# Will this change to a Trainium2 kernel pass its check?

The kernel runs 3 model parts in a row (pythia1b, helium, granmoe) on the 8 cores of one Trainium2 chip. It is written with Tile and Bass and kept as a source tree under src/, which a build step joins into one file. The check builds it, runs it in the instruction-level simulator with the race detector on, and compares the outputs with a reference. The source before the change passes.

## The change

~~~diff
--- a/src/granmoe/plan.py
+++ b/src/granmoe/plan.py
@@ -3,19 +3,19 @@
 from src.granmoe.config import COLUMNS, HEAD, LANES, NEW, PADDED, PAIRS, ROWS, SEQS, TILES
 SMALL = 8192
 BUFFERS = [
-    ("k_past", "w1", 49152, (ROWS, SEQS, LANES * HEAD), BF16, "down_b", "down_b"),
+    ("k_past", "act", 36864, (ROWS, SEQS, LANES * HEAD), BF16, "front", "up"),
     ("v_stage", "w3", 28672, (ROWS, SEQS, LANES * HEAD), BF16, "gate_up", "gate_up"),
     ("v_past", "w3", 16384, (NEW + 1, LANES, SEQS * HEAD), BF16, "gate_up", "decode"),
     ("g_wq", "act", 27648, (P, TILES, 2 * HEAD), BF16, "front", "up"),
     ("g_wk", "act", 29696, (P, TILES, HEAD), BF16, "front", "up"),
     ("g_wv", "act", 30720, (P, TILES, HEAD), BF16, "front", "up"),
     ("f_tmp", "act", 31744, (P, 2, TILES * HEAD), F32, "front", "up"),
-    ("g_wo", "w2", 28160, (P, 2, 1024), BF16, "gate_up", "final"),
-    ("keys_t", "act", 49152, (P, PAIRS, COLUMNS), BF16, "down_b", "decode"),
+    ("g_wo", "w2", 28672, (P, 2, 1024), BF16, "gate_up", "final"),
+    ("keys_t", "act", 49152, (P, PAIRS, COLUMNS), BF16, "up", "decode"),
     ("f_q", "act", 57984, (P, TILES, 2, 2 * HEAD), BF16, "front", "decode"),
     ("f_k", "act", 62080, (P, TILES, 2 * HEAD), BF16, "front", "decode"),
     ("f_v", "act", 64128, (P, TILES, 2 * HEAD), BF16, "front", "decode"),
-    ("recv_z", "w1", 56832, (P, 8, 256), BF16, "fold", "final"),
+    ("recv_z", "w1", 45056, (P, 8, 256), BF16, "hdown", "final"),
     ("g_trig", "const", 3264, (P, 2, 32), BF16, "front", "final"),
     ("parity", "const", 2816, (P, PAIRS, 2, 2), F32, "front", "final"),
     ("pick_new", "const", 3008, (NEW + 1, P), BF16, "front", "final"),
--- a/src/granmoe/prepare.py
+++ b/src/granmoe/prepare.py
@@ -32,6 +32,9 @@
 def repeat_keys(k):
     k.hold(k.pool, k.keys_made)
     k.keys_repeated = k.done("pool", k.pool.tensor_copy(k.a["keys_t"][:, :, PAST:], k.a["keys_t"][:, :, : COLUMNS - PAST]))
+def clear_parts(k):
+    k.hold(k.pool, k.gate_up_done, k.now("pool"))
+    k.parts_cleared = k.done("pool", k.pool.memset(k.a["recv_z"], 0.0))
 def clear_new_value(k):
     k.hold(k.pool, k.now("pool"))
     k.value_cleared = k.settle("pool", k.pool.memset(k.a["v_past"][64 : NEW + 1, LANES - 1, :], 0.0))
--- a/src/granmoe/project.py
+++ b/src/granmoe/project.py
@@ -6,7 +6,6 @@
 def by_group(ap):
     return ap.rearrange("p g (r a) -> p r a g", a=2)
 def clear(k):
-    k.pool.memset(k.a["recv_z"], 0.0)
     k.pool.memset(k.a["g_x"], 0.0)
     k.cleared = k.settle("pool", k.pool.memset(k.a["g_mix"], 0.0))
 def inputs(k, bank):
--- a/src/helium/gate_up.py
+++ b/src/helium/gate_up.py
@@ -1,13 +1,21 @@
 from src.common.kit import ACT, ALU
 from src.common.shapes import HALF, TILES, by_tile
 from src.helium.config import tile_rows
+def tile_of(k, name, d):
+    block = d // 2
+    if name == "w_gate":
+        return by_tile(k.a[name])[:, d, :], k.loaded[f"w_gate{block // 2}"]
+    if block < 5:
+        return by_tile(k.a["h_up_lo"])[:, d, :], k.loaded[f"h_up_lo{int(block > 1)}"]
+    return by_tile(k.a["h_up_hi"])[:, d - 10, :], k.loaded["h_up_hi0"]
 def product(k, name, f, bank):
-    rows, w = tile_rows(f), by_tile(k.a[name])
+    rows = tile_rows(f)
     k.bank(bank)
     out = k.a.f32(bank, rows, HALF)
     for d in range(TILES):
-        k.hold(k.pe, k.h_in_ready[d], k.loaded[f"{name}{d // 4}"])
-        last = k.pe.matmul(out, w[:, d, 128 * f : 128 * f + rows], k.a["h_in"][:, d, :], start=d == 0, stop=d == TILES - 1)
+        w, loaded = tile_of(k, name, d)
+        k.hold(k.pe, k.h_in_ready[d], loaded)
+        last = k.pe.matmul(out, w[:, 128 * f : 128 * f + rows], k.a["h_in"][:, d, :], start=d == 0, stop=d == TILES - 1)
     return k.done("pe", last)
 def join(k, f, banks, gated, upped):
     rows, slot = tile_rows(f), f % 2
--- a/src/helium/load.py
+++ b/src/helium/load.py
@@ -1,8 +1,17 @@
 from src.common.shapes import rows_by_block
 from src.helium.config import HID_TILES, tile_rows
-def gate_or_up(k, source, to):
-    w = rows_by_block(k.ins["helium_" + source], 8)
-    return [(f"{to}{i}", k.a[to][:, 2 * i : 2 * i + 2, :], w[:, 2 * i : 2 * i + 2, :]) for i in range(4)]
+def _blocks(k, source, to, first, *counts):
+    w, loads, at = rows_by_block(k.ins["helium_" + source], 8), [], 0
+    for n, count in enumerate(counts):
+        loads.append((f"{to}{n}", k.a[to][:, at : at + count, :], w[:, first + at : first + at + count, :]))
+        at += count
+    return loads
+def gate(k):
+    return _blocks(k, "w_gate", "w_gate", 0, 2, 2, 2, 2)
+def up_low(k):
+    return _blocks(k, "w_up", "h_up_lo", 0, 2, 3)
+def up_high(k):
+    return _blocks(k, "w_up", "h_up_hi", 5, 3)
 def down(k):
     w, last = k.ins["helium_w_down"], HID_TILES - 1
     parts = [(f"h_down{n}", k.a["h_down"][:, 3 * n : 3 * n + 3, :], w[384 * n : 384 * n + 384, :].rearrange("(f p) d -> p f d", p=128)) for n in range(2)]
--- a/src/helium/plan.py
+++ b/src/helium/plan.py
@@ -3,8 +3,9 @@
 from src.helium.config import HIDDEN
 BUFFERS = [
     ("w_gate", "w1", 0, (P, 8, 2 * HIDDEN), BF16, "attend", "gate_up"),
-    ("h_down", "w1", 28160, (P, 7, 2048), BF16, "down_a", "hdown"),
-    ("h_up", "w2", 0, (P, 8, 2 * HIDDEN), BF16, "down_b", "gate_up"),
+    ("h_up_lo", "w1", 28160, (P, 5, 2 * HIDDEN), BF16, "attend", "gate_up"),
+    ("h_up_hi", "w1", 49152, (P, 3, 2 * HIDDEN), BF16, "down_a", "gate_up"),
+    ("h_down", "w2", 0, (P, 7, 2048), BF16, "down_a", "hdown"),
     ("h_sq", "act", 21504, (P, 8, 2, HALF), BF16, "gate_up", "gate_up"),
     ("h_in", "act", 27648, (P, TILES, HALF), BF16, "gate_up", "gate_up"),
     ("h_hid", "act", 0, (P, 7, HALF), BF16, "gate_up", "hdown"),
--- a/src/pythia1b/mlp.py
+++ b/src/pythia1b/mlp.py
@@ -1,28 +1,31 @@
 from src.common.kit import ACT
-from src.common.shapes import HALF, P, T, TILES, by_tile
+from src.common.shapes import HALF, P, TILES, by_tile
 from src.pythia1b.config import HID_TILES, LANES
 from src.pythia1b.plan import B_UP
-def up(k, f, bank):
+def tokens_of(half):
+    return slice(half * HALF, (half + 1) * HALF)
+def up(k, f, half, bank):
     w = by_tile(k.a["w_up"], LANES)
     k.bank(bank)
-    out = k.a.f32(bank, P, T)
+    out = k.a.f32(bank, P, HALF)
     for d in range(TILES):
         k.hold(k.pe, k.loaded[f"w_up{d // 4}"], k.h_m_ready[d])
         cols = w[:, d, :].rearrange("p (q g) -> p g q", g=HID_TILES)[:, f, :]
-        last = k.pe.matmul(out, cols, k.a["h_m"][:, d, :], start=d == 0, stop=d == TILES - 1)
+        last = k.pe.matmul(out, cols, k.a["h_m"][:, d, tokens_of(half)], start=d == 0, stop=d == TILES - 1)
     return k.done("pe", last)
-def gelu(k, f, bank, filled):
+def gelu(k, f, half, bank, filled):
     k.hold(k.act, filled)
-    out, bias = k.a.f32(bank, P, T), k.a["bias"][:, B_UP + f : B_UP + f + 1]
-    k.hid_ready[f] = k.done("act", k.act.activation(k.a["hid"][:, f, :], out, ACT.Gelu_apprx_tanh, bias=bias, scale=1.0))
-    k.release(bank, k.hid_ready[f])
+    out, bias = k.a.f32(bank, P, HALF), k.a["bias"][:, B_UP + f : B_UP + f + 1]
+    hid = k.a["hid"][:, f, tokens_of(half)]
+    k.hid_ready[half, f] = k.done("act", k.act.activation(hid, out, ACT.Gelu_apprx_tanh, bias=bias, scale=1.0))
+    k.release(bank, k.hid_ready[half, f])
 def down(k, d, half, bank):
     i, j = divmod(d, 2)
     k.bank(bank)
     out = k.a.f32(bank, P, HALF)
-    tokens = slice(half * HALF, (half + 1) * HALF)
-    parts = [("w_o", k.mixed, k.a["w_o"][:, e, :], k.a["mix_t"][:, e, tokens]) for e in range(2)]
-    parts += [(f"w_down{f // 2}", k.hid_ready[f], k.a["w_down"][:, f, :], k.a["hid"][:, f, tokens]) for f in range(HID_TILES)]
+    parts = [("w_o", k.mixed, k.a["w_o"][:, e, :], k.a["mix_t"][:, e, tokens_of(half)]) for e in range(2)]
+    for f in range(HID_TILES):
+        parts.append((f"w_down{f // 2}", k.hid_ready[half, f], k.a["w_down"][:, f, :], k.a["hid"][:, f, tokens_of(half)]))
     for n, (name, ready, w, moving) in enumerate(parts):
         k.hold(k.pe, k.loaded[name], ready)
         cols = w.rearrange("p (i q j) -> p i j q", i=8, j=2)[:, i, j, :]
--- a/src/pythia1b/prompt.py
+++ b/src/pythia1b/prompt.py
@@ -1,12 +1,12 @@
 from src.common import vectors
 from src.common.shapes import P
 from src.pythia1b import attend, mlp, norm, project, rope, spread
-UP_BANKS = (6, 1, 2, 3, 0, 1, 2, 3)
+UP_BANKS = (6, 1, 0, 2, 3, 4, 1, 0)
 def warm(k, count, bank=0):
     for _ in range(count):
         k.pe.matmul(k.a.f32(bank, P, P), k.a["ident"], k.a["ones"], start=True, stop=True)
 def front(k):
-    k.h_a_ready, k.h_m_ready, k.hid_ready, k.turned = [None] * 16, [None] * 16, [None] * 8, []
+    k.h_a_ready, k.h_m_ready, k.hid_ready, k.turned = [None] * 16, [None] * 16, {}, []
     vectors.widen_biases(k)
     k.act.preload_act_table_set("natural_log_exp_and_others")
     warm(k, 40)
@@ -35,30 +35,34 @@
     k.k_filled = k.done("pe", last)
     project.evacuate(k)
 def attention_and_up(k):
-    filled = [mlp.up(k, 0, 6)]
+    def up(f):
+        filled[f] = mlp.up(k, f, 1, UP_BANKS[f])
+    filled = {}
+    up(0)
+    up(1)
     rope.tables(k)
     swapped = [rope.swap(k, name, bank, made[0]) for name, bank, made in (("q_t", 2, k.q_made), ("k_t", 3, k.k_made))]
     for name, bank, mark in (("q_t", 2, swapped[0]), ("k_t", 3, swapped[1])):
         k.turned.append(rope.turn(k, name, bank, mark))
-    filled.append(mlp.up(k, 1, 1))
+    up(2)
+    up(3)
     banks = (4, 5, 7)
     scored = [attend.scores(k, n, banks[n]) for n in range(3)]
     powers = [attend.softmax(k, n, banks[n], scored[n]) for n in range(3)]
     divided = [attend.divide(k, n, powers[n]) for n in range(3)]
     k.act.preload_act_table_set("gelu_apprx_tanh_and_others")
     k.softmax_done = divided[-1]
-    filled.append(mlp.up(k, 2, 2))
-    for f in range(3):
-        mlp.gelu(k, f, UP_BANKS[f], filled[f])
-    copied = [attend.transpose(k, m, (4, 5, 7)[m], divided[-1]) for m in range(3)]
-    filled.append(mlp.up(k, 3, 3))
-    mlp.gelu(k, 3, 3, filled[3])
+    up(4)
+    up(5)
+    for f in range(6):
+        mlp.gelu(k, f, 1, UP_BANKS[f], filled[f])
+    copied = [attend.transpose(k, m, (5, 7, 6)[m], divided[-1]) for m in range(3)]
+    up(6)
+    up(7)
     for e in range(2):
-        attend.mix(k, e, 4 + e, copied[-1])
-    for f in range(4, 8):
-        filled.append(mlp.up(k, f, UP_BANKS[f]))
-        mlp.gelu(k, f, UP_BANKS[f], filled[f])
-    k.up_done = filled[-1]
+        attend.mix(k, e, 2 + e, copied[-1])
+    for f in (6, 7):
+        mlp.gelu(k, f, 1, UP_BANKS[f], filled[f])
 def down_second_half(k):
     for d in range(16):
         bank = 4 + d % 4
--- a/src/pythia1b/second.py
+++ b/src/pythia1b/second.py
@@ -2,16 +2,19 @@
 from src.granmoe import prepare
 from src.pythia1b import mlp
 BEFORE = 6
-KEY_BANKS = (4, 5, 6, 7)
+KEY_BANKS = (5, 6, 7, 0)
 def turn_keys(k):
     transposed = [prepare.transpose_keys(k, group, bank) for group, bank in enumerate(KEY_BANKS)]
     for group, bank in enumerate(KEY_BANKS):
         prepare.keep_keys(k, group, bank, transposed[group])
-def down_first_half(k, tiles):
-    for d in tiles:
+def up_first_half(k, tiles):
+    for f in tiles:
+        mlp.gelu(k, f, 0, f % 4, mlp.up(k, f, 0, f % 4))
+    k.up_done = k.now("pe")
+def down_first_half(k):
+    for d in range(16):
         bank = d % 4
         mlp.keep_part(k, d, "send_a", bank, mlp.down(k, d, 0, bank))
-def close(k):
     k.parts_a = (k.now("act"), k.now("dve"))
     k.down_a_done = k.now("pe")
     k.piece_b = rows_from_tiles(k, "own_b", "piece_b", 6, *k.folded_b)
--- a/src/schedule.py
+++ b/src/schedule.py
@@ -32,28 +32,32 @@
     store.decoded(k)
 def layer_one(k):
     vectors.load_gains(k)
-    k.stream.feed(load.prompt(k) + load.projections(k) + load.up(k))
+    k.stream.feed(load.prompt(k))
+    projections = load.projections(k)
+    k.stream.feed(projections[:1], k.loaded["x0"])
+    k.stream.feed(projections[1:2], k.loaded["x1"])
+    k.stream.feed(projections[2:] + load.up(k))
     vectors.load_rest(k)
-    k.stream.feed(load.out(k) + g_load.projections(k))
+    k.stream.feed(load.out(k) + g_load.projections(k) + g_load.past(k, "k_past", "k_past"))
     prompt.front(k)
     prompt.projections(k)
-    k.stream.feed(h_load.gate_or_up(k, "w_gate", "w_gate"), k.k_filled)
+    k.stream.feed(h_load.gate(k) + h_load.up_low(k), k.k_filled)
     prompt.attention_and_up(k)
     k.hold(k.pool, k.softmax_done)
     prepare.fold_weights(k)
-    exchange.signal(k, "ready", k.now("pool"))
-    k.stream.feed(g_load.past(k, "k_past", "k_past") + h_load.gate_or_up(k, "w_up", "h_up"), k.up_done)
+    second.turn_keys(k)
+    exchange.signal(k, "ready", k.now("pool"), k.keys_read)
     prompt.down_second_half(k)
     exchange.scatter_parts(k, "part_b", "send_b", "recv_b", *k.parts_b, arrival(k, "ready"))
-    second.turn_keys(k)
-    second.down_first_half(k, range(second.BEFORE))
+    second.up_first_half(k, range(second.BEFORE))
     k.folded_b = finish.fold_on_pe(k, 1, "recv_b", "own_b", 4, arrival(k, "part_b"))
     exchange.gather(k, "y", exchange.flat(k.a["own_b"]), k.a["recv_y"], *k.folded_b)
-    second.down_first_half(k, range(second.BEFORE, 16))
-    second.close(k)
+    second.up_first_half(k, range(second.BEFORE, 8))
+    k.stream.feed(h_load.up_high(k), arrival(k, "y"), exchange.sent(k, "y"), k.up_done)
+    second.down_first_half(k)
     exchange.scatter_parts(k, "part_a", "send_a", "recv_a", *k.parts_a)
-    quiet = [mark(k, name) for name in ("part_b", "y", "part_a") for mark in (arrival, exchange.sent)]
-    k.stream.feed(h_load.down(k) + g_load.past(k, "v_past", "v_stage") + g_load.output(k), *quiet, k.down_a_done)
+    quiet = (arrival(k, "part_a"), exchange.sent(k, "part_a"))
+    k.stream.feed(h_load.down(k) + g_load.past(k, "v_past", "v_stage") + g_load.output(k), *quiet)
 def layer_two(k):
     k.hold(k.pool, k.down_a_done)
     project.clear(k)
@@ -64,9 +68,10 @@
     rows_b = exchange.rows_job(k, "rows_b", "piece_b", "rows_b", k.piece_b, arrival(k, "part_a"))
     rows_a = exchange.rows_job(k, "rows_a", "piece_a", "rows_a", k.piece_a)
     exchange.to_root(k, [rows_b, rows_a])
+    prepare.clear_parts(k)
     k.shared = {}
     h_body.down_tiles(k, range(8))
-    exchange.gather(k, "x", k.a["send_x"], k.a["recv_x"], *k.shared.values(), arrival(k, "gated"))
+    exchange.gather(k, "x", k.a["send_x"], k.a["recv_x"], *k.shared.values(), arrival(k, "gated"), k.parts_cleared)
     prepare.sort_values(k, 1)
     h_body.down_tiles(k, range(8, 16, 2))
     exchange.scatter_lane(k, "part_h0", "send_h", 0, "recv_h0", *k.parts_h)
~~~

## Review

The diff gives k_past, recv_z, g_wo and h_down new places in w1, w2 and act, splits h_up in two, and changes the phases of some buffers, among them k_past and recv_z. This grep looks for buffer tuples in w1, w2, w3, act and const over src. Which other buffers share those bytes, and over which phases?

~~~text
$ grep -rnE '"(w1|w2|w3|act|const)", |PHASES|"down_b"|"hdown"' src
src/common/kit.py:19:    def open(self, name, ends=("pe", "act", "dve")):
src/common/arena.py:6:PHASES = ("front", "qk", "attend", "up", "down_b", "down_a", "fold", "gate_up", "hdown", "decode", "final")
src/common/arena.py:15:        self.span = range(PHASES.index(first), PHASES.index(last) + 1)
src/common/order.py:2:ENGINES = ("pe", "act", "dve", "pool", "sp")
src/common/consts.py:9:    ("ident", "const", 1856, (P, P), BF16, "front", "final"),
src/common/consts.py:10:    ("ones", "const", 2112, (P, P), BF16, "front", "final"),
src/common/consts.py:11:    ("causal", "const", 2368, (P, P), BF16, "front", "final"),
src/common/consts.py:12:    ("turn", "const", 2624, (64, 64), BF16, "front", "final"),
src/common/consts.py:13:    ("eps", "const", 2752, (P, 1), F32, "front", "final"),
src/common/consts.py:14:    ("eps_ln", "const", 2784, (P, 1), F32, "front", "final"),
src/common/vectors.py:40:    k.gains_made = k.done("act", last)
src/common/norms.py:10:    k.settle("act", k.act.activation(out, total, ACT.Ln, bias=eps, scale=1.0 / width))
src/common/norms.py:11:    return k.done("act", k.act.activation(out, out, ACT.Exp, scale=-0.5))
src/common/norms.py:13:    k.settle("act", k.act.activation(junk, rows, ACT.Identity, accum_out=sums[:, 0:1]))
src/common/norms.py:14:    k.settle("act", k.act.mul(sums[:, 1:2], sums[:, 0:1], -1.0 / rows.shape[-1]))
src/common/norms.py:16:    return k.done("act", k.act.activation(junk, rows, ACT.Square, bias=sums[:, 1:2], accum_out=sums[:, 2:3]))
src/pythia1b/spread.py:26:        k.h_m_ready[d] = k.done("act", k.act.activation(k.a["h_m"][:, d, :], out[:, d % 2, :], ACT.Identity, bias=bias, scale=gain))
src/pythia1b/mlp.py:17:    k.hid_ready[f] = k.done("act", k.act.activation(k.a["hid"][:, f, :], out, ACT.Gelu_apprx_tanh, bias=bias, scale=1.0))
src/pythia1b/mlp.py:38:        kept = k.done("act", k.act.copy(k.a[send][:, d, :], out))
src/pythia1b/project.py:30:        k.q_made[e] = k.done("act", k.act.activation(k.a["q_t"][:, e, :], k.a.f32(Q_BANK + e, P, T), ACT.Identity, bias=bias, scale=1.0))
src/pythia1b/project.py:37:    k.v_ready = k.done("act", k.act.copy(k.a["v_r"][:, 2, :], k.a.f32(1, P, OWN)))
src/pythia1b/rope.py:14:    k.tables_made = k.done("act", k.act.copy(k.a["rope_tab"], out))
src/pythia1b/plan.py:4:    ("x", "w1", 0, (P, 3, 2048), BF16, "front", "front"),
src/pythia1b/plan.py:5:    ("w_v", "w1", 12288, (P, 2, 2048), BF16, "front", "qk"),
src/pythia1b/plan.py:6:    ("w_q", "w1", 20480, (P, 2, 2048), BF16, "front", "qk"),
src/pythia1b/plan.py:7:    ("w_k", "w1", 28672, (P, 2, 2048), BF16, "front", "qk"),
src/pythia1b/plan.py:8:    ("h_a", "w1", 36864, (P, TILES, T), BF16, "front", "qk"),
src/pythia1b/plan.py:9:    ("h_m", "w1", 49152, (P, TILES, T), BF16, "front", "up"),
src/pythia1b/plan.py:10:    ("w_up", "w2", 0, (P, 2, 8192), BF16, "front", "up"),
src/pythia1b/plan.py:11:    ("w_o", "w3", 0, (P, 2, 2048), BF16, "front", "down_a"),
src/pythia1b/plan.py:12:    ("w_down", "w3", 8192, (P, 8, 2048), BF16, "front", "down_a"),
src/pythia1b/plan.py:13:    ("hid", "act", 0, (P, 8, T), BF16, "attend", "down_a"),
src/pythia1b/plan.py:14:    ("q_t", "act", 6144, (P, 2, T), BF16, "qk", "attend"),
src/pythia1b/plan.py:15:    ("k_t", "act", 7680, (P, 2, T), BF16, "qk", "attend"),
src/pythia1b/plan.py:16:    ("junk", "act", 12288, (P, 2048), BF16, "front", "front"),
src/pythia1b/plan.py:17:    ("v_r", "act", 13824, (P, 3, OWN), BF16, "qk", "attend"),
src/pythia1b/plan.py:18:    ("probs", "act", 11520, (P, 3, T), BF16, "attend", "attend"),
src/pythia1b/plan.py:19:    ("probs_t", "act", 9216, (P, 3, T), BF16, "attend", "attend"),
src/pythia1b/plan.py:20:    ("mix_t", "act", 15360, (P, 2, T), BF16, "attend", "down_a"),
src/pythia1b/plan.py:21:    ("rope_tab", "act", 16896, (64, 2, T), BF16, "front", "attend"),
(122 lines in all)
~~~

The output showed the phase order in src/common/arena.py:6 and the first rows of src/pythia1b/plan.py, among them h_m at w1 49152 and w_up at w2 0, but was cut at 40 of 122 lines. Narrowed to w1, w2, w3 and act tuples ending at up or later: which buffers lie beside the moved ones?

~~~text
$ grep -rnE '", "(w[123]|act)", [0-9]+, .*"(up|down_b|down_a|fold|gate_up|hdown|decode|final)"\)' src
src/pythia1b/plan.py:9:    ("h_m", "w1", 49152, (P, TILES, T), BF16, "front", "up"),
src/pythia1b/plan.py:10:    ("w_up", "w2", 0, (P, 2, 8192), BF16, "front", "up"),
src/pythia1b/plan.py:11:    ("w_o", "w3", 0, (P, 2, 2048), BF16, "front", "down_a"),
src/pythia1b/plan.py:12:    ("w_down", "w3", 8192, (P, 8, 2048), BF16, "front", "down_a"),
src/pythia1b/plan.py:13:    ("hid", "act", 0, (P, 8, T), BF16, "attend", "down_a"),
src/pythia1b/plan.py:20:    ("mix_t", "act", 15360, (P, 2, T), BF16, "attend", "down_a"),
src/pythia1b/plan.py:23:    ("send_b", "act", 21504, (P, TILES, HALF), BF16, "down_b", "fold"),
src/pythia1b/plan.py:24:    ("recv_b", "act", 27648, (P, 8, 2 * HALF), BF16, "down_b", "fold"),
src/pythia1b/plan.py:25:    ("send_a", "act", 6144, (P, TILES, HALF), BF16, "down_a", "gate_up"),
src/pythia1b/plan.py:26:    ("recv_a", "act", 33792, (P, 8, 2 * HALF), BF16, "down_b", "gate_up"),
src/pythia1b/plan.py:27:    ("own_b", "act", 12288, (P, 2, HALF), BF16, "fold", "hdown"),
src/pythia1b/plan.py:28:    ("own_a", "act", 13440, (P, 2, HALF), BF16, "fold", "gate_up"),
src/pythia1b/plan.py:29:    ("fold_tmp", "act", 20480, (P, HALF), F32, "fold", "gate_up"),
src/pythia1b/plan.py:30:    ("recv_y", "act", 39936, (P, 8, 2 * HALF), BF16, "down_b", "decode"),
src/pythia1b/plan.py:31:    ("piece_b", "act", 16896, (96, 2, OWN), BF16, "fold", "gate_up"),
src/pythia1b/plan.py:32:    ("piece_a", "act", 17920, (96, 2, OWN), BF16, "fold", "gate_up"),
src/pythia1b/plan.py:33:    ("x_own", "act", 66176, (96, 4, OWN), BF16, "front", "gate_up"),
src/pythia1b/plan.py:34:    ("rows_b", "w3", 0, (96, 2, 2048), BF16, "fold", "gate_up"),
src/pythia1b/plan.py:35:    ("rows_a", "w3", 8192, (96, 2, 2048), BF16, "fold", "gate_up"),
src/granmoe/plan.py:6:    ("k_past", "w1", 49152, (ROWS, SEQS, LANES * HEAD), BF16, "down_b", "down_b"),
src/granmoe/plan.py:7:    ("v_stage", "w3", 28672, (ROWS, SEQS, LANES * HEAD), BF16, "gate_up", "gate_up"),
src/granmoe/plan.py:8:    ("v_past", "w3", 16384, (NEW + 1, LANES, SEQS * HEAD), BF16, "gate_up", "decode"),
src/granmoe/plan.py:9:    ("g_wq", "act", 27648, (P, TILES, 2 * HEAD), BF16, "front", "up"),
src/granmoe/plan.py:10:    ("g_wk", "act", 29696, (P, TILES, HEAD), BF16, "front", "up"),
src/granmoe/plan.py:11:    ("g_wv", "act", 30720, (P, TILES, HEAD), BF16, "front", "up"),
src/granmoe/plan.py:12:    ("f_tmp", "act", 31744, (P, 2, TILES * HEAD), F32, "front", "up"),
src/granmoe/plan.py:13:    ("g_wo", "w2", 28160, (P, 2, 1024), BF16, "gate_up", "final"),
src/granmoe/plan.py:14:    ("keys_t", "act", 49152, (P, PAIRS, COLUMNS), BF16, "down_b", "decode"),
src/granmoe/plan.py:15:    ("f_q", "act", 57984, (P, TILES, 2, 2 * HEAD), BF16, "front", "decode"),
src/granmoe/plan.py:16:    ("f_k", "act", 62080, (P, TILES, 2 * HEAD), BF16, "front", "decode"),
src/granmoe/plan.py:17:    ("f_v", "act", 64128, (P, TILES, 2 * HEAD), BF16, "front", "decode"),
src/granmoe/plan.py:18:    ("recv_z", "w1", 56832, (P, 8, 256), BF16, "fold", "final"),
src/helium/plan.py:5:    ("w_gate", "w1", 0, (P, 8, 2 * HIDDEN), BF16, "attend", "gate_up"),
src/helium/plan.py:6:    ("h_down", "w1", 28160, (P, 7, 2048), BF16, "down_a", "hdown"),
src/helium/plan.py:7:    ("h_up", "w2", 0, (P, 8, 2 * HIDDEN), BF16, "down_b", "gate_up"),
src/helium/plan.py:8:    ("h_sq", "act", 21504, (P, 8, 2, HALF), BF16, "gate_up", "gate_up"),
src/helium/plan.py:9:    ("h_in", "act", 27648, (P, TILES, HALF), BF16, "gate_up", "gate_up"),
src/helium/plan.py:10:    ("h_hid", "act", 0, (P, 7, HALF), BF16, "gate_up", "hdown"),
src/helium/plan.py:11:    ("h_root", "act", 2688, (P, HALF), F32, "gate_up", "gate_up"),
src/helium/plan.py:12:    ("h_tmp0", "act", 3456, (P, 2, HALF), F32, "gate_up", "gate_up"),
(49 lines in all)
~~~

Set against the rows of both listings, the diff puts h_up_lo over bytes of w_k and h_a, k_past over bytes of recv_a and recv_y, and the start of recv_z inside h_up_lo's range, with phases meant to separate them; the second list was cut at 40 of 49. The diff now passes waits to k.stream.feed: how does src/common/stream.py order and count loads?

~~~text
$ cat -n src/common/stream.py | sed -n '1,60p'
1	from src.common.order import Count
2	SLOTS = 8
3	class Stream:
4	    def __init__(self, k):
5	        self.k, self.next = k, 0
6	        self.slots = [Count(k, f"stream_{n}", step=16) for n in range(SLOTS)]
7	    def load(self, name, out, in_, *after):
8	        k, slot = self.k, self.slots[self.next % SLOTS]
9	        self.next += 1
10	        for mark in after:
11	            k.hold(k.sp, mark)
12	        if slot.value:
13	            k.hold(k.sp, slot.now())
14	        k.loaded[name] = slot.mark(k.sp.dma_start(out=out, in_=in_))
15	        return k.loaded[name]
16	    def marks(self, name):
17	        return [mark for part, mark in self.k.loaded.items() if part.rstrip("0123456789") == name]
18	    def feed(self, loads, *after):
19	        for name, out, in_ in loads:
20	            self.load(name, out, in_, *after)
~~~

src/common/stream.py:6-15 showed eight slots with 16-step counts, waits held on k.sp before each load, and a wait on the slot's previous load before reuse. In the diff h_up_hi waits on arrival y and sent y, and the ready signal gains k.keys_read. Who issues and counts these in src/common/exchange.py?

~~~text
$ cat -n src/common/exchange.py | sed -n '1,80p'
1	from concourse.libnrt import PhysicalAddress
2	from concourse.replica_groups import get_dma_mask_from_physical, logical_to_physical_core_id
3	from src.common.order import Mark
4	from src.common.shapes import CORES, OWN
5	NODE_CORES = 128
6	class Port:
7	    def __init__(self, k, name):
8	        self.arrived, self.sent = (k.tc.alloc_semaphore(f"{kind}_{name}") for kind in ("arrived", "sent"))
9	        self.total, self.to_root = 0, False
10	def _open(k, name, after):
11	    port = k.ports[name] = Port(k, name)
12	    k.hold(k.pool, *after)
13	    return port
14	def _send(k, name, out, in_, after, **pattern):
15	    port = _open(k, name, after)
16	    inst = k.pool.remote_dma_broadcast_einops(out, in_, port.arrived, port.sent, **pattern)
17	    port.total = inst.ins.remote_sem_inc()
18	def to_root(k, jobs):
19	    ports = [Port(k, name) for name, _, _ in jobs]
20	    for arm in k.pool.switch_core_id(n=NODE_CORES):
21	        rank = arm.logical % CORES
22	        root = PhysicalAddress.from_phys(logical_to_physical_core_id(arm.logical - rank))
23	        mask = get_dma_mask_from_physical(arm.pa.phys, root.phys)
24	        for port, (_, transfers, after) in zip(ports, jobs):
25	            for mark in after:
26	                k.pool.wait_ge(mark.sem, mark.value)
27	            for to, source in transfers:
28	                k.pool.remote_dma(to(rank), source, port.arrived, port.sent, root.pnc, root.rid, mask)
29	            if rank:
30	                k.pool.sem_inc(port.arrived, sum(_engines(r) for r in range(CORES)) * len(transfers))
31	        for port, (_, transfers, _) in zip(ports, jobs):
32	            k.pool.wait_ge(port.sent, _engines(rank) * len(transfers))
33	        assert mask.bit_count() == _engines(rank)
34	    for port, (name, transfers, _) in zip(ports, jobs):
35	        port.total = sum(_engines(r) for r in range(CORES)) * len(transfers)
36	        port.to_root = True
37	        k.ports[name] = port
38	def all_sent(k):
39	    for name, port in k.ports.items():
40	        if not port.to_root:
41	            k.hold(k.pool, sent(k, name))
42	def _engines(rank):
43	    return 16 if rank < CORES // 2 else 8
44	def arrival(k, name):
45	    return Mark(k.ports[name].arrived, k.ports[name].total, None)
46	def sent(k, name):
47	    return Mark(k.ports[name].sent, k.pool.remote_dma_broadcast_local_sem_inc, None)
48	def signal(k, name, *after):
49	    port = _open(k, name, after)
50	    inst = k.pool.remote_sem_update_broadcast(port.arrived, port.sent)
51	    port.total = inst.ins.remote_sem_inc()
52	def flat(ap):
53	    return ap.rearrange("p a b -> p (a b)")
54	def scatter_parts(k, name, send, recv, *after):
55	    _send(k, name, k.a[recv], flat(k.a[send]), after, rearrange="R p (S f) -> S p R f")
56	def scatter_lane(k, name, send, lane, recv, *after):
57	    tiles = k.a[send].rearrange("p (i j) t -> p j i t", j=2)[:, lane]
58	    _send(k, name, k.a[recv], tiles, after, rearrange="R p S t -> S p R t")
59	def gather(k, name, mine, every, *after):
60	    _send(k, name, every, mine, after, repeat="R p f -> S p R f")
61	def rows_job(k, name, piece, rows, *after):
62	    def half(n):
63	        return lambda rank: k.a[rows][:, n, rank * OWN : (rank + 1) * OWN]
64	    return name, [(half(n), k.a[piece][:, n, :]) for n in range(2)], after
~~~

src/common/exchange.py:10-17 and 48-51 showed sends and signals issued on k.pool after k.hold on their marks; arrival waits for the port's total, sent for a local count. The diff takes banks 0 to 7 in new orders and lets h_up_lo load after k.k_filled. Which lines in src/pythia1b take or release banks or hold an engine?

~~~text
$ grep -rnE 'k\.bank\(|release\(|hold\(|preload_act|k_filled|_BANK|bank = |^def (tables|swap|turn|scores|softmax|divide|transpose|mix|up|keep_part)' src/pythia1b
src/pythia1b/norm.py:6:    k.hold(k.dve, *marks)
src/pythia1b/norm.py:11:    k.hold(k.dve, k.loaded["x0"])
src/pythia1b/norm.py:13:    k.hold(k.act, first)
src/pythia1b/norm.py:16:    k.hold(k.act, k.loaded["x1"])
src/pythia1b/norm.py:19:    k.hold(k.dve, k.loaded["x2"])
src/pythia1b/norm.py:21:    k.hold(k.act, third)
src/pythia1b/norm.py:23:    k.hold(k.act, squared)
src/pythia1b/spread.py:8:def transpose(k, n, pair):
src/pythia1b/spread.py:9:    k.hold(k.pe, k.normed[n])
src/pythia1b/spread.py:11:        k.bank(bank_of(pair))
src/pythia1b/spread.py:19:    k.hold(k.dve, filled, k.gains_made)
src/pythia1b/spread.py:23:    k.hold(k.act, k.h_a_ready[2 * pair + 1])
src/pythia1b/spread.py:27:    k.release(bank_of(pair), k.h_m_ready[2 * pair + 1])
src/pythia1b/mlp.py:5:def up(k, f, bank):
src/pythia1b/mlp.py:7:    k.bank(bank)
src/pythia1b/mlp.py:10:        k.hold(k.pe, k.loaded[f"w_up{d // 4}"], k.h_m_ready[d])
src/pythia1b/mlp.py:15:    k.hold(k.act, filled)
src/pythia1b/mlp.py:18:    k.release(bank, k.hid_ready[f])
src/pythia1b/mlp.py:21:    k.bank(bank)
src/pythia1b/mlp.py:27:        k.hold(k.pe, k.loaded[name], ready)
src/pythia1b/mlp.py:31:def keep_part(k, d, send, bank, filled):
src/pythia1b/mlp.py:34:        k.hold(k.dve, filled)
src/pythia1b/mlp.py:37:        k.hold(k.act, filled)
src/pythia1b/mlp.py:39:    k.release(bank, kept)
src/pythia1b/project.py:5:Q_BANK, K_BANK = 2, 4
src/pythia1b/project.py:9:        k.bank(0)
src/pythia1b/project.py:10:        k.bank(1)
src/pythia1b/project.py:11:    k.hold(k.pe, k.h_a_ready[d], k.loaded[f"w_v{d // 8}"])
src/pythia1b/project.py:18:    k.hold(k.pe, k.loaded[f"{name}{d // 8}"])
src/pythia1b/project.py:21:            k.bank(bank + e)
src/pythia1b/project.py:26:    k.hold(k.act, k.q_filled, k.biases_made)
src/pythia1b/project.py:27:    k.hold(k.dve, k.k_filled, k.biases_made)
src/pythia1b/project.py:30:        k.q_made[e] = k.done("act", k.act.activation(k.a["q_t"][:, e, :], k.a.f32(Q_BANK + e, P, T), ACT.Identity, bias=bias, scale=1.0))
src/pythia1b/project.py:31:        k.release(Q_BANK + e, k.q_made[e])
src/pythia1b/project.py:33:        k.k_made[e] = k.done("dve", k.dve.tensor_scalar(k.a["k_t"][:, e, :], k.a.f32(K_BANK + e, P, T), bias, None, ALU.add))
src/pythia1b/project.py:34:        k.release(K_BANK + e, k.k_made[e])
src/pythia1b/project.py:35:    k.hold(k.act, k.v_filled)
src/pythia1b/project.py:38:    k.release(0, k.v_ready)
src/pythia1b/project.py:39:    k.release(1, k.v_ready)
src/pythia1b/rope.py:4:def tables(k):
(96 lines in all)
~~~

The rows showed src/pythia1b/project.py:9-39 with banks 0 and 1 for v, 2 and 4 upward for q and k, but the list was cut at src/pythia1b/rope.py:4, so the banks of rope.py and attend.py stay open. Who sets and waits on the marks the diff leans on: gate_up_done, keys_read, cleared, up_done, and who touches recv_z, k_past and keys_t?

~~~text
$ grep -rnE 'gate_up_done|keys_read|keys_made|keys_repeated|k\.cleared|recv_z|up_done|hid_ready|"gated"|"x"|k_past|"keys_t"|down_a_done|softmax_done|signal\(' src
src/main.py:17:        "granmoe_k_past": HEADS, "granmoe_v_past": HEADS,
src/schedule.py:18:        section.finish("w_o w_down", k.down_a_done)
src/schedule.py:19:        section.finish("x w_v w_q w_k h_a h_m", k.up_done)
src/schedule.py:20:        section.finish("w_gate", k.gate_up_done)
src/schedule.py:42:    k.hold(k.pool, k.softmax_done)
src/schedule.py:44:    exchange.signal(k, "ready", k.now("pool"))
src/schedule.py:45:    k.stream.feed(g_load.past(k, "k_past", "k_past") + h_load.gate_or_up(k, "w_up", "h_up"), k.up_done)
src/schedule.py:56:    k.stream.feed(h_load.down(k) + g_load.past(k, "v_past", "v_stage") + g_load.output(k), *quiet, k.down_a_done)
src/schedule.py:58:    k.hold(k.pool, k.down_a_done)
src/schedule.py:63:    exchange.signal(k, "gated", k.gate_up_done, k.piece_a)
src/schedule.py:69:    exchange.gather(k, "x", k.a["send_x"], k.a["recv_x"], *k.shared.values(), arrival(k, "gated"))
src/schedule.py:79:    z = ("z", [(lambda rank: k.a["recv_z"][:, rank, :], k.a["g_part"])], (k.part_z,))
src/common/exchange.py:48:def signal(k, name, *after):
src/pythia1b/norm.py:5:    x, root = k.a["x"][:, n, :], k.a["norm_scale"][:, n : n + 1]
src/pythia1b/norm.py:9:    x, stats, moments, sums = k.a["x"], k.a["stats"], k.a["moments"], k.a["act_sums"]
src/pythia1b/spread.py:13:    x = k.a["x"][:, n, :].rearrange("p (i q j) -> p i j q", i=2, j=LANES)
src/pythia1b/mlp.py:17:    k.hid_ready[f] = k.done("act", k.act.activation(k.a["hid"][:, f, :], out, ACT.Gelu_apprx_tanh, bias=bias, scale=1.0))
src/pythia1b/mlp.py:18:    k.release(bank, k.hid_ready[f])
src/pythia1b/mlp.py:25:    parts += [(f"w_down{f // 2}", k.hid_ready[f], k.a["w_down"][:, f, :], k.a["hid"][:, f, tokens]) for f in range(HID_TILES)]
src/pythia1b/plan.py:4:    ("x", "w1", 0, (P, 3, 2048), BF16, "front", "front"),
src/pythia1b/prompt.py:9:    k.h_a_ready, k.h_m_ready, k.hid_ready, k.turned = [None] * 16, [None] * 16, [None] * 8, []
src/pythia1b/prompt.py:49:    k.softmax_done = divided[-1]
src/pythia1b/prompt.py:61:    k.up_done = filled[-1]
src/pythia1b/load.py:5:    return [(f"x{n}", k.a["x"][:, n, :], x[:, n, :]) for n in range(3)]
src/pythia1b/second.py:16:    k.down_a_done = k.now("pe")
src/granmoe/project.py:9:    k.pool.memset(k.a["recv_z"], 0.0)
src/granmoe/project.py:11:    k.cleared = k.settle("pool", k.pool.memset(k.a["g_mix"], 0.0))
src/granmoe/project.py:17:    k.hold(k.pe, arrival(k, "x"))
src/granmoe/project.py:21:    k.hold(k.dve, k.done("pe", last), k.cleared)
src/granmoe/project.py:50:    k.hold(k.dve, k.keys_repeated)
src/granmoe/project.py:53:    k.key_ready = k.done("dve", k.dve.tensor_tensor(k.a["keys_t"][:, :, PAST], k.a["g_ktmp"][:, :, 0], k.a["g_ktmp"][:, :, 1], ALU.add))
src/granmoe/plan.py:6:    ("k_past", "w1", 49152, (ROWS, SEQS, LANES * HEAD), BF16, "down_b", "down_b"),
src/granmoe/plan.py:14:    ("keys_t", "act", 49152, (P, PAIRS, COLUMNS), BF16, "down_b", "decode"),
src/granmoe/plan.py:18:    ("recv_z", "w1", 56832, (P, 8, 256), BF16, "fold", "final"),
src/granmoe/finish.py:20:        last = k.pe.matmul(out, k.a["ident"], k.a["recv_z"][:, r, :], start=r == 0, stop=r == CORES - 1)
src/granmoe/prepare.py:16:    k.hold(k.pe, k.loaded["k_past"])
src/granmoe/prepare.py:22:                keys = k.a["k_past"][:, b, HEAD * lane : HEAD * (lane + 1)]
src/granmoe/prepare.py:25:    k.keys_read = k.done("pe", last)
src/granmoe/prepare.py:26:    return k.keys_read
src/granmoe/prepare.py:29:    pairs = k.a["keys_t"][:, group * GROUP : (group + 1) * GROUP, :PAST]
(46 lines in all)
~~~

src/common/exchange.py's to_root sends z (src/schedule.py:79); src/granmoe/finish.py:20 reads recv_z on k.pe; src/granmoe/project.py:17 holds k.pe on arrival x, and keys_read is set at src/granmoe/prepare.py:25. src/schedule.py:18-20 names up_done in section.finish. In what order do engines run layers one and two there?

~~~text
$ cat -n src/schedule.py | sed -n '8,87p'
8	from src.helium import load as h_load
9	from src.pythia1b import finish, load, prompt, second
10	def run(k):
11	    with k.open("constants", ends=("pool",)):
12	        consts.emit(k)
13	        prepare.constants(k)
14	    with k.open("stack") as section:
15	        layer_one(k)
16	        layer_two(k)
17	        layer_three(k)
18	        section.finish("w_o w_down", k.down_a_done)
19	        section.finish("x w_v w_q w_k h_a h_m", k.up_done)
20	        section.finish("w_gate", k.gate_up_done)
21	        section.finish("g_wq g_wk g_wv f_tmp bias_raw", k.now("pool"))
22	        k.hold(k.sp, arrival(k, "part_h1"))
23	        store.rows_landed(k, section, "rows_b", "rows_b")
24	        store.rows_landed(k, section, "rows_a", "rows_a")
25	    store.prompt_rows(k, 1, "rows_b")
26	    store.prompt_rows(k, 0, "rows_a")
27	    with k.open("final") as section:
28	        store.rows_landed(k, section, "rows_h", "rows_h")
29	        g_finish.fold(k, 1)
30	        exchange.all_sent(k)
31	    store.helium_rows(k)
32	    store.decoded(k)
33	def layer_one(k):
34	    vectors.load_gains(k)
35	    k.stream.feed(load.prompt(k) + load.projections(k) + load.up(k))
36	    vectors.load_rest(k)
37	    k.stream.feed(load.out(k) + g_load.projections(k))
38	    prompt.front(k)
39	    prompt.projections(k)
40	    k.stream.feed(h_load.gate_or_up(k, "w_gate", "w_gate"), k.k_filled)
41	    prompt.attention_and_up(k)
42	    k.hold(k.pool, k.softmax_done)
43	    prepare.fold_weights(k)
44	    exchange.signal(k, "ready", k.now("pool"))
45	    k.stream.feed(g_load.past(k, "k_past", "k_past") + h_load.gate_or_up(k, "w_up", "h_up"), k.up_done)
46	    prompt.down_second_half(k)
47	    exchange.scatter_parts(k, "part_b", "send_b", "recv_b", *k.parts_b, arrival(k, "ready"))
48	    second.turn_keys(k)
49	    second.down_first_half(k, range(second.BEFORE))
50	    k.folded_b = finish.fold_on_pe(k, 1, "recv_b", "own_b", 4, arrival(k, "part_b"))
51	    exchange.gather(k, "y", exchange.flat(k.a["own_b"]), k.a["recv_y"], *k.folded_b)
52	    second.down_first_half(k, range(second.BEFORE, 16))
53	    second.close(k)
54	    exchange.scatter_parts(k, "part_a", "send_a", "recv_a", *k.parts_a)
55	    quiet = [mark(k, name) for name in ("part_b", "y", "part_a") for mark in (arrival, exchange.sent)]
56	    k.stream.feed(h_load.down(k) + g_load.past(k, "v_past", "v_stage") + g_load.output(k), *quiet, k.down_a_done)
57	def layer_two(k):
58	    k.hold(k.pool, k.down_a_done)
59	    project.clear(k)
60	    prepare.clear_new_value(k)
61	    prepare.repeat_keys(k)
62	    h_body.gate_and_up(k)
63	    exchange.signal(k, "gated", k.gate_up_done, k.piece_a)
64	    rows_b = exchange.rows_job(k, "rows_b", "piece_b", "rows_b", k.piece_b, arrival(k, "part_a"))
65	    rows_a = exchange.rows_job(k, "rows_a", "piece_a", "rows_a", k.piece_a)
66	    exchange.to_root(k, [rows_b, rows_a])
67	    k.shared = {}
68	    h_body.down_tiles(k, range(8))
69	    exchange.gather(k, "x", k.a["send_x"], k.a["recv_x"], *k.shared.values(), arrival(k, "gated"))
70	    prepare.sort_values(k, 1)
71	    h_body.down_tiles(k, range(8, 16, 2))
72	    exchange.scatter_lane(k, "part_h0", "send_h", 0, "recv_h0", *k.parts_h)
73	    prepare.sort_values(k, 2)
74	    h_body.down_tiles(k, range(9, 16, 2))
75	    prepare.sort_values(k, 3)
76	    exchange.scatter_lane(k, "part_h1", "send_h", 1, "recv_h1", *k.parts_h)
77	def layer_three(k):
78	    g_body.decode(k)
79	    z = ("z", [(lambda rank: k.a["recv_z"][:, rank, :], k.a["g_part"])], (k.part_z,))
80	    exchange.to_root(k, [z, exchange.rows_job(k, "rows_h", "piece_h", "rows_h", k.piece_h)])
~~~

src/schedule.py:38-44 showed front, projections, attention, fold_weights, then ready; lines 63-69 put gated ahead of to_root and x. The new UP_BANKS give f=1 bank 1 before rope.tables and f=2 bank 0, with banks of rope and attend still unread. Which banks do tables, swap, scores, transpose and mix take and release, and where does bias_raw lie?

~~~text
$ grep -rnE '^def (tables|swap|turn|scores|softmax|divide|transpose|mix)|k\.bank\(|release\(|k\.a\.(f32|bf16)\(([0-9]|bank,)|"bias|"(act|const)", [0-9]+, .*"(front|qk|attend)"\)' src/pythia1b
src/pythia1b/spread.py:8:def transpose(k, n, pair):
src/pythia1b/spread.py:11:        k.bank(bank_of(pair))
src/pythia1b/spread.py:27:    k.release(bank_of(pair), k.h_m_ready[2 * pair + 1])
src/pythia1b/mlp.py:7:    k.bank(bank)
src/pythia1b/mlp.py:8:    out = k.a.f32(bank, P, T)
src/pythia1b/mlp.py:16:    out, bias = k.a.f32(bank, P, T), k.a["bias"][:, B_UP + f : B_UP + f + 1]
src/pythia1b/mlp.py:18:    k.release(bank, k.hid_ready[f])
src/pythia1b/mlp.py:21:    k.bank(bank)
src/pythia1b/mlp.py:22:    out = k.a.f32(bank, P, HALF)
src/pythia1b/mlp.py:32:    out = k.a.f32(bank, P, HALF)
src/pythia1b/mlp.py:39:    k.release(bank, kept)
src/pythia1b/project.py:9:        k.bank(0)
src/pythia1b/project.py:10:        k.bank(1)
src/pythia1b/project.py:12:    pair, single = k.a.f32(0, P, 2, OWN), k.a.f32(1, P, OWN)
src/pythia1b/project.py:21:            k.bank(bank + e)
src/pythia1b/project.py:29:        bias = k.a["bias"][:, B_Q + e : B_Q + e + 1]
src/pythia1b/project.py:31:        k.release(Q_BANK + e, k.q_made[e])
src/pythia1b/project.py:32:        bias = k.a["bias"][:, B_K + e : B_K + e + 1]
src/pythia1b/project.py:34:        k.release(K_BANK + e, k.k_made[e])
src/pythia1b/project.py:36:    k.act.copy(k.a["v_r"][:, 0:2, :], k.a.f32(0, P, 2, OWN))
src/pythia1b/project.py:37:    k.v_ready = k.done("act", k.act.copy(k.a["v_r"][:, 2, :], k.a.f32(1, P, OWN)))
src/pythia1b/project.py:38:    k.release(0, k.v_ready)
src/pythia1b/project.py:39:    k.release(1, k.v_ready)
src/pythia1b/rope.py:4:def tables(k):
src/pythia1b/rope.py:5:    k.bank(0)
src/pythia1b/rope.py:7:    out = k.a.bf16(0, 64, 2, T)
src/pythia1b/rope.py:15:    k.release(0, k.tables_made)
src/pythia1b/rope.py:16:def swap(k, name, bank, ready):
src/pythia1b/rope.py:17:    k.bank(bank)
src/pythia1b/rope.py:19:    return k.done("pe", k.pe.matmul(k.a.f32(bank, 64, T), k.a["turn"], k.a[name][0:64, 0, :], start=True, stop=True))
src/pythia1b/rope.py:20:def turn(k, name, bank, swapped):
src/pythia1b/rope.py:24:    read = k.done("dve", k.dve.tensor_tensor(tmp[:, 1, :], k.a.f32(bank, 64, T), tab[:, 1, :], ALU.mult))
src/pythia1b/rope.py:25:    k.release(bank, read)
src/pythia1b/plan.py:14:    ("q_t", "act", 6144, (P, 2, T), BF16, "qk", "attend"),
src/pythia1b/plan.py:15:    ("k_t", "act", 7680, (P, 2, T), BF16, "qk", "attend"),
src/pythia1b/plan.py:16:    ("junk", "act", 12288, (P, 2048), BF16, "front", "front"),
src/pythia1b/plan.py:17:    ("v_r", "act", 13824, (P, 3, OWN), BF16, "qk", "attend"),
src/pythia1b/plan.py:18:    ("probs", "act", 11520, (P, 3, T), BF16, "attend", "attend"),
src/pythia1b/plan.py:19:    ("probs_t", "act", 9216, (P, 3, T), BF16, "attend", "attend"),
src/pythia1b/plan.py:21:    ("rope_tab", "act", 16896, (64, 2, T), BF16, "front", "attend"),
(78 lines in all)
~~~

src/pythia1b/rope.py:5-15 puts tables on bank 0 with a release, swap takes its argument, and src/pythia1b/project.py:38-39 releases 0 and 1; attend.py and bias_raw were cut off. First-half gelu reads k.a bias (src/pythia1b/mlp.py:16) later than before. In src/pythia1b/plan.py, where do bias and bias_raw lie, and what else sits in act 36864 to 57984?

~~~text
$ cat -n src/pythia1b/plan.py | sed -n '1,60p'
1	from src.common.arena import BF16, F32
2	from src.common.shapes import HALF, OWN, P, T, TILES
3	BUFFERS = [
4	    ("x", "w1", 0, (P, 3, 2048), BF16, "front", "front"),
5	    ("w_v", "w1", 12288, (P, 2, 2048), BF16, "front", "qk"),
6	    ("w_q", "w1", 20480, (P, 2, 2048), BF16, "front", "qk"),
7	    ("w_k", "w1", 28672, (P, 2, 2048), BF16, "front", "qk"),
8	    ("h_a", "w1", 36864, (P, TILES, T), BF16, "front", "qk"),
9	    ("h_m", "w1", 49152, (P, TILES, T), BF16, "front", "up"),
10	    ("w_up", "w2", 0, (P, 2, 8192), BF16, "front", "up"),
11	    ("w_o", "w3", 0, (P, 2, 2048), BF16, "front", "down_a"),
12	    ("w_down", "w3", 8192, (P, 8, 2048), BF16, "front", "down_a"),
13	    ("hid", "act", 0, (P, 8, T), BF16, "attend", "down_a"),
14	    ("q_t", "act", 6144, (P, 2, T), BF16, "qk", "attend"),
15	    ("k_t", "act", 7680, (P, 2, T), BF16, "qk", "attend"),
16	    ("junk", "act", 12288, (P, 2048), BF16, "front", "front"),
17	    ("v_r", "act", 13824, (P, 3, OWN), BF16, "qk", "attend"),
18	    ("probs", "act", 11520, (P, 3, T), BF16, "attend", "attend"),
19	    ("probs_t", "act", 9216, (P, 3, T), BF16, "attend", "attend"),
20	    ("mix_t", "act", 15360, (P, 2, T), BF16, "attend", "down_a"),
21	    ("rope_tab", "act", 16896, (64, 2, T), BF16, "front", "attend"),
22	    ("rope_tmp", "act", 18432, (64, 2, T), F32, "qk", "attend"),
23	    ("send_b", "act", 21504, (P, TILES, HALF), BF16, "down_b", "fold"),
24	    ("recv_b", "act", 27648, (P, 8, 2 * HALF), BF16, "down_b", "fold"),
25	    ("send_a", "act", 6144, (P, TILES, HALF), BF16, "down_a", "gate_up"),
26	    ("recv_a", "act", 33792, (P, 8, 2 * HALF), BF16, "down_b", "gate_up"),
27	    ("own_b", "act", 12288, (P, 2, HALF), BF16, "fold", "hdown"),
28	    ("own_a", "act", 13440, (P, 2, HALF), BF16, "fold", "gate_up"),
29	    ("fold_tmp", "act", 20480, (P, HALF), F32, "fold", "gate_up"),
30	    ("recv_y", "act", 39936, (P, 8, 2 * HALF), BF16, "down_b", "decode"),
31	    ("piece_b", "act", 16896, (96, 2, OWN), BF16, "fold", "gate_up"),
32	    ("piece_a", "act", 17920, (96, 2, OWN), BF16, "fold", "gate_up"),
33	    ("x_own", "act", 66176, (96, 4, OWN), BF16, "front", "gate_up"),
34	    ("rows_b", "w3", 0, (96, 2, 2048), BF16, "fold", "gate_up"),
35	    ("rows_a", "w3", 8192, (96, 2, 2048), BF16, "fold", "gate_up"),
36	    ("gains", "const", 0, (P, 88), F32, "front", "final"),
37	    ("rows_ln", "const", 4096, (8, 1024), BF16, "front", "front"),
38	    ("rows_rms", "const", 6144, (12, OWN), BF16, "front", "front"),
39	    ("bias_raw", "const", 864, (P, 20), BF16, "front", "final"),
40	    ("bias", "const", 928, (P, 20), F32, "front", "final"),
41	    ("stats", "const", 1024, (P, 2, 4, 6), F32, "front", "front"),
42	    ("moments", "const", 1312, (P, 2, 2), F32, "front", "front"),
43	    ("norm_scale", "const", 1344, (P, 3), F32, "front", "front"),
44	    ("act_sums", "const", 1376, (P, 4), F32, "front", "front"),
45	    ("row_max", "const", 1408, (P, 3, 2), F32, "front", "attend"),
46	    ("row_sum", "const", 1440, (P, 3, 2), F32, "front", "attend"),
47	    ("trig_raw", "const", 1472, (P, 3, 2, 32), BF16, "front", "front"),
48	]
49	GAIN_A, BIAS_A, GAIN_M, BIAS_M, GAIN_H, GAIN_G = 0, 16, 32, 48, 64, 80
50	B_Q, B_K, B_V, B_UP, B_O, B_DOWN, B_OUT = 0, 2, 4, 6, 14, 16, 18
~~~

src/pythia1b/plan.py:24-30 and 39-40 answered: bias and bias_raw sit in const to final, and act 36864 to 57984 there holds recv_a and recv_y from down_b on. h_down now takes w2 0 to 28672 through hdown, and the helium rows after line 12 were cut. Does any other w1, w2 or w3 buffer lie there, and does arena.py assert on overlap?

~~~text
$ grep -rnE '", "w[123]", |"act", (3[3-9]|4|5)[0-9]{3,4},|assert |raise |gate_up_done =|keys_made =|def (bank|release|hold|finish)\(' src
src/common/kit.py:21:    def hold(self, engine, *marks):
src/common/kit.py:31:    def bank(self, number):
src/common/kit.py:34:    def release(self, number, *marks):
src/common/arena.py:16:        assert offset % 32 == 0 and offset + self.bytes <= ZONES[zone][1], f"{name}: does not fit its zone"
src/common/arena.py:27:                assert new.name not in self.buffers, f"{new.name}: placed twice"
src/common/arena.py:29:                    assert not new.clashes(old), f"{new.name} and {old.name} share bytes in one phase"
src/common/order.py:22:    def finish(self, names, *marks):
src/common/order.py:27:        assert k.section is None
src/common/order.py:57:                assert mark.section == self.name, f"{name}: finished at a mark of section {mark.section}"
src/common/order.py:63:def hold(k, engine, marks):
src/common/order.py:67:        assert mark.section in (None, k.section.name), f"a mark of section {mark.section} is waited for in {k.section.name}"
src/common/exchange.py:33:        assert mask.bit_count() == _engines(rank)
src/pythia1b/plan.py:4:    ("x", "w1", 0, (P, 3, 2048), BF16, "front", "front"),
src/pythia1b/plan.py:5:    ("w_v", "w1", 12288, (P, 2, 2048), BF16, "front", "qk"),
src/pythia1b/plan.py:6:    ("w_q", "w1", 20480, (P, 2, 2048), BF16, "front", "qk"),
src/pythia1b/plan.py:7:    ("w_k", "w1", 28672, (P, 2, 2048), BF16, "front", "qk"),
src/pythia1b/plan.py:8:    ("h_a", "w1", 36864, (P, TILES, T), BF16, "front", "qk"),
src/pythia1b/plan.py:9:    ("h_m", "w1", 49152, (P, TILES, T), BF16, "front", "up"),
src/pythia1b/plan.py:10:    ("w_up", "w2", 0, (P, 2, 8192), BF16, "front", "up"),
src/pythia1b/plan.py:11:    ("w_o", "w3", 0, (P, 2, 2048), BF16, "front", "down_a"),
src/pythia1b/plan.py:12:    ("w_down", "w3", 8192, (P, 8, 2048), BF16, "front", "down_a"),
src/pythia1b/plan.py:26:    ("recv_a", "act", 33792, (P, 8, 2 * HALF), BF16, "down_b", "gate_up"),
src/pythia1b/plan.py:30:    ("recv_y", "act", 39936, (P, 8, 2 * HALF), BF16, "down_b", "decode"),
src/pythia1b/plan.py:34:    ("rows_b", "w3", 0, (96, 2, 2048), BF16, "fold", "gate_up"),
src/pythia1b/plan.py:35:    ("rows_a", "w3", 8192, (96, 2, 2048), BF16, "fold", "gate_up"),
src/granmoe/plan.py:6:    ("k_past", "w1", 49152, (ROWS, SEQS, LANES * HEAD), BF16, "down_b", "down_b"),
src/granmoe/plan.py:7:    ("v_stage", "w3", 28672, (ROWS, SEQS, LANES * HEAD), BF16, "gate_up", "gate_up"),
src/granmoe/plan.py:8:    ("v_past", "w3", 16384, (NEW + 1, LANES, SEQS * HEAD), BF16, "gate_up", "decode"),
src/granmoe/plan.py:13:    ("g_wo", "w2", 28160, (P, 2, 1024), BF16, "gate_up", "final"),
src/granmoe/plan.py:14:    ("keys_t", "act", 49152, (P, PAIRS, COLUMNS), BF16, "down_b", "decode"),
src/granmoe/plan.py:15:    ("f_q", "act", 57984, (P, TILES, 2, 2 * HEAD), BF16, "front", "decode"),
src/granmoe/plan.py:18:    ("recv_z", "w1", 56832, (P, 8, 256), BF16, "fold", "final"),
src/granmoe/plan.py:23:    ("g_sq", "w1", SMALL + 512, (P, TILES, SEQS), BF16, "hdown", "decode"),
src/granmoe/plan.py:24:    ("g_root", "w1", SMALL + 896, (P, SEQS), F32, "hdown", "decode"),
src/granmoe/plan.py:25:    ("g_mask", "w1", SMALL + 992, (P, PAIRS, 2, 2), F32, "hdown", "decode"),
src/granmoe/plan.py:26:    ("g_q", "w1", SMALL + 1184, (P, PAIRS, 2, 2), BF16, "hdown", "decode"),
src/granmoe/plan.py:27:    ("g_ktmp", "w1", SMALL + 1280, (P, PAIRS, 2), F32, "hdown", "decode"),
src/granmoe/plan.py:28:    ("g_v", "w1", SMALL + 1376, (P, SEQS), F32, "hdown", "decode"),
src/granmoe/plan.py:29:    ("g_top", "w1", SMALL + 1472, (P, 2, 48), F32, "hdown", "decode"),
src/granmoe/plan.py:30:    ("g_diff", "w1", SMALL + 1856, (P, LANES, 48), F32, "hdown", "decode"),
(53 lines in all)
~~~

src/common/arena.py:29 asserts when two buffers clash in one phase; src/granmoe/plan.py:23-30 puts g_sq to g_diff in w1 from SMALL on at hdown, under recv_z; rows after line 30 and the helium rows were cut. Do any remaining w1 or w2 rows, or gate_up_done's definition and keep_keys' engine, decide against the new places of h_down, g_wo and recv_z?

~~~text
$ grep -rnE '", "w[12]", .*"(down_a|fold|gate_up|hdown|decode|final)", "|gate_up_done = |keys_made = |\("(rows_h|send_h|send_x|recv_x|recv_h0|recv_h1|g_x|g_mix)", "' src
src/granmoe/plan.py:13:    ("g_wo", "w2", 28160, (P, 2, 1024), BF16, "gate_up", "final"),
src/granmoe/plan.py:18:    ("recv_z", "w1", 56832, (P, 8, 256), BF16, "fold", "final"),
src/granmoe/plan.py:22:    ("g_x", "const", 3392, (P, TILES, PADDED), BF16, "gate_up", "decode"),
src/granmoe/plan.py:23:    ("g_sq", "w1", SMALL + 512, (P, TILES, SEQS), BF16, "hdown", "decode"),
src/granmoe/plan.py:24:    ("g_root", "w1", SMALL + 896, (P, SEQS), F32, "hdown", "decode"),
src/granmoe/plan.py:25:    ("g_mask", "w1", SMALL + 992, (P, PAIRS, 2, 2), F32, "hdown", "decode"),
src/granmoe/plan.py:26:    ("g_q", "w1", SMALL + 1184, (P, PAIRS, 2, 2), BF16, "hdown", "decode"),
src/granmoe/plan.py:27:    ("g_ktmp", "w1", SMALL + 1280, (P, PAIRS, 2), F32, "hdown", "decode"),
src/granmoe/plan.py:28:    ("g_v", "w1", SMALL + 1376, (P, SEQS), F32, "hdown", "decode"),
src/granmoe/plan.py:29:    ("g_top", "w1", SMALL + 1472, (P, 2, 48), F32, "hdown", "decode"),
src/granmoe/plan.py:30:    ("g_diff", "w1", SMALL + 1856, (P, LANES, 48), F32, "hdown", "decode"),
src/granmoe/plan.py:31:    ("g_p", "w1", SMALL + 2624, (P, LANES, 48), BF16, "hdown", "decode"),
src/granmoe/plan.py:32:    ("g_tmp", "w1", SMALL + 3008, (P, 3, 48), F32, "hdown", "decode"),
src/granmoe/plan.py:33:    ("g_mix", "const", 3904, (P, 16, 2, 2), BF16, "gate_up", "decode"),
src/granmoe/plan.py:34:    ("g_part", "w1", SMALL + 3584, (P, 256), BF16, "hdown", "decode"),
src/granmoe/plan.py:35:    ("g_rows", "w1", SMALL + 4096, (P, 256), F32, "hdown", "final"),
src/granmoe/plan.py:36:    ("g_out", "w1", SMALL + 5120, (P, 256), BF16, "hdown", "final"),
src/granmoe/prepare.py:30:    k.keys_made = k.done("dve", k.dve.tensor_copy(pairs, k.a.bf16(bank, P, GROUP, PAST)))
src/helium/body.py:32:    k.gate_up_done = k.now("pe")
src/helium/plan.py:6:    ("h_down", "w1", 28160, (P, 7, 2048), BF16, "down_a", "hdown"),
src/helium/plan.py:14:    ("send_h", "act", 21504, (P, TILES, HALF), BF16, "hdown", "decode"),
src/helium/plan.py:15:    ("send_x", "act", 69760, (P, 192), BF16, "hdown", "decode"),
src/helium/plan.py:16:    ("recv_h0", "act", 27648, (P, 8, HALF), BF16, "hdown", "decode"),
src/helium/plan.py:17:    ("recv_h1", "act", 30720, (P, 8, HALF), BF16, "hdown", "decode"),
src/helium/plan.py:18:    ("recv_x", "act", 33792, (P, 8, 192), BF16, "hdown", "decode"),
src/helium/plan.py:21:    ("rows_h", "w1", 0, (96, 2, 2048), BF16, "hdown", "final"),
~~~

The rows put rows_h, g_rows and g_out low in w1, clear of recv_z; src/helium/body.py:32 sets gate_up_done as now on pe. The diff sends up f=5 to bank 4, a score bank, without waiting on divided. Does src/pythia1b/attend.py release each score bank after its last reader?

~~~text
$ cat -n src/pythia1b/attend.py | sed -n '1,70p'
1	from concourse import mybir
2	from src.common.kit import ACT, ALU
3	from src.common.shapes import P, T
4	from src.pythia1b.config import ROWS, SCORE_SCALE
5	from src.pythia1b.plan import B_V
6	def scores(k, n, bank):
7	    keys = P * (n + 1)
8	    k.bank(bank)
9	    k.hold(k.pe, *k.turned, k.q_made[1], k.k_made[1])
10	    out = k.a.f32(bank, P, T)[:, :keys]
11	    for e in range(2):
12	        k.pe.matmul(out, k.a["q_t"][:, e, n * P : keys], k.a["k_t"][:, e, :keys], start=e == 0, stop=False)
13	    return k.done("pe", k.pe.matmul(out[:, n * P : keys], k.a["ident"], k.a["causal"], start=False, stop=True))
14	def softmax(k, n, bank, scored):
15	    keys = P * (n + 1)
16	    s = k.a.f32(bank, P, T)[:, :keys]
17	    top, total, p = k.a["row_max"][:, n, :], k.a["row_sum"][:, n, :], k.a["probs"][:, n, :keys]
18	    k.hold(k.dve, scored)
19	    k.settle("dve", k.dve.tensor_reduce(top[:, 0:1], s, axis=mybir.AxisListType.X, op=ALU.max))
20	    k.hold(k.act, k.done("dve", k.dve.tensor_scalar(top[:, 1:2], top[:, 0:1], -SCORE_SCALE, None, ALU.mult)))
21	    powers = k.done("act", k.act.activation(p, s, ACT.Exp, bias=top[:, 1:2], scale=SCORE_SCALE, accum_out=total[:, 0:1]))
22	    k.release(bank, powers)
23	    return powers
24	def divide(k, n, powers):
25	    keys = P * (n + 1)
26	    total, p = k.a["row_sum"][:, n, :], k.a["probs"][:, n, :keys]
27	    k.hold(k.dve, powers)
28	    k.settle("dve", k.dve.reciprocal(total[:, 1:2], total[:, 0:1]))
29	    return k.done("dve", k.dve.tensor_scalar(p, p, total[:, 1:2], None, ALU.mult))
30	def transpose(k, m, bank, divided):
31	    k.bank(bank)
32	    k.hold(k.pe, divided)
33	    out = k.a.bf16(bank, P, T)
34	    for n in range(m, ROWS):
35	        last = k.pe.transpose(out[:, n * P : (n + 1) * P], k.a["probs"][:, n, m * P : (m + 1) * P], k.a["ident"])
36	    k.hold(k.dve, k.done("pe", last))
37	    copied = k.done("dve", k.dve.tensor_copy(k.a["probs_t"][:, m, m * P :], out[:, m * P :]))
38	    k.release(bank, copied)
39	    return copied
40	def mix(k, e, bank, copied):
41	    k.bank(bank)
42	    k.hold(k.pe, k.v_ready, copied)
43	    out = k.a.f32(bank, P, T)
44	    for m in range(ROWS):
45	        v = k.a["v_r"][:, m, :].rearrange("p (q j) -> p j q", j=2)[:, e, :]
46	        last = k.pe.matmul(out[:, m * P :], v, k.a["probs_t"][:, m, m * P :], start=m == 0, stop=m == ROWS - 1)
47	    k.hold(k.act, k.done("pe", last))
48	    mixed = k.done("act", k.act.activation(k.a["mix_t"][:, e, :], out, ACT.Identity, bias=k.a["bias"][:, B_V + e : B_V + e + 1], scale=1.0))
49	    k.release(bank, mixed)
50	    k.mixed = mixed
~~~

src/pythia1b/attend.py:18-22 releases a score bank at the Exp after its DVE reader, and lines 30-49 release transposes and mixes, so up f=5 on bank 4 is guarded. Does the changed kernel pass? The order of V, Q and K matmuls, and the bodies of hold and bank, were not read.

## Verdict

1. The change splits up into halves, reorders PSUM banks, loads k_past and h_up_lo early, and moves h_down, g_wo and recv_z. 2. k_past at act 36864 shares bytes with recv_a and recv_y (src/pythia1b/plan.py:26, 30). Formerly it lay in w1. Now ready waits for keys_read (prepare.py:25); part_b waits for ready, y for folded_b, which needs part_b, and part_a follows on Pool: closed. 3. h_up_lo overwrites w_k and h_a after k_filled, the last projection matmul; that V and Q stand before it on PE is likely, not read. h_up_hi overwrites h_m, guarded by up_done, now taken after up_first_half. 4. recv_z at w1 45056 meets h_up_lo's tail. clear_parts waits for gate_up_done (helium/body.py:32); gather x waits for parts_cleared, and PE waits for x (granmoe/project.py:17) before decode and z: closed. 5. h_down, g_wo and v_stage overwrite w_up and w_down after arrival and sent of part_a, itself after parts_a, so down_a_done is implied. The w1 and w2 rows read show no clash, and arena.py:29 asserts it. 6. Banks: tables releases 0 (rope.py:15), turn 2 and 3, Exp 4, 5 and 7 (attend.py:22), gelu those of up, transpose and mix theirs (attend.py:38, 49), before their reuse. 7. SP blocks in order (stream.py:10-13), but y and up_done need no later load: no deadlock. The heaviest risk, recv_z, is ordered. Bodies of hold and bank stay open, likely sound.

Forecast: passes.

## The check

~~~text
tile_stack_pythia1b_helium_granmoe.py: 41 modules, 1448 lines
Relative error of output 0 in the simulator: 4.123e-03
Relative error of output 1 in the simulator: 4.886e-03
Relative error of output 2 in the simulator: 4.886e-03
1 passed
~~~

## What the pass rests on

The check passed on all outputs, which does not show which wait carries it. Pool already waits for gate_up_done at gated, and turn_keys stands on PE before part_b's matmuls, so up_done on the h_up_hi load is a more telling wait. How does the race detector in lib/concourse define RaceCondition: by happens-before or by simulated time?

~~~text
$ grep -rnE 'RaceCondition|race_detect|vector.?clock|happens.?before' lib/concourse
(library or docs, not printed)
~~~

The changed src/ now stands, so line numbers have moved. Where do up_done and the h_up_hi load stand in the changed src/, and does any other line wait for up_done before that load?

~~~text
$ grep -rnE 'up_done|up_high|h_up_hi|folded_b|"y"' src
src/schedule.py:19:        section.finish("x w_v w_q w_k h_a h_m", k.up_done)
src/schedule.py:20:        section.finish("w_gate", k.gate_up_done)
src/schedule.py:53:    k.folded_b = finish.fold_on_pe(k, 1, "recv_b", "own_b", 4, arrival(k, "part_b"))
src/schedule.py:54:    exchange.gather(k, "y", exchange.flat(k.a["own_b"]), k.a["recv_y"], *k.folded_b)
src/schedule.py:56:    k.stream.feed(h_load.up_high(k), arrival(k, "y"), exchange.sent(k, "y"), k.up_done)
src/schedule.py:67:    exchange.signal(k, "gated", k.gate_up_done, k.piece_a)
src/pythia1b/second.py:13:    k.up_done = k.now("pe")
src/pythia1b/second.py:20:    k.piece_b = rows_from_tiles(k, "own_b", "piece_b", 6, *k.folded_b)
src/granmoe/prepare.py:36:    k.hold(k.pool, k.gate_up_done, k.now("pool"))
src/helium/body.py:11:    k.hold(k.act, arrival(k, "y"), sent(k, "part_b"))
src/helium/body.py:12:    k.hold(k.dve, arrival(k, "y"))
src/helium/body.py:32:    k.gate_up_done = k.now("pe")
src/helium/plan.py:7:    ("h_up_hi", "w1", 49152, (P, 3, 2 * HIDDEN), BF16, "down_a", "gate_up"),
src/helium/load.py:13:def up_high(k):
src/helium/load.py:14:    return _blocks(k, "w_up", "h_up_hi", 5, 3)
src/helium/gate_up.py:10:    return by_tile(k.a["h_up_hi"])[:, d - 10, :], k.loaded["h_up_hi0"]
~~~

The lib grep pointed to lib/concourse/race_detector.pyi:41-53 and 141; the src grep showed up_done waited for by a load just at src/schedule.py:56, beside y, which leaves after folded_b at line 54. Does race_detector.pyi say whether order is taken from semaphores or from simulated time?

~~~text
$ cat -n lib/concourse/race_detector.pyi | sed -n '1,80p'
(library or docs, not printed)
~~~

src/common/order.py:63 defines hold, whose body was left open. Does hold emit a wait for each mark, and could another mark on the same engine stand in for up_done on k.sp?

~~~text
$ cat -n src/common/order.py | sed -n '1,80p'
1	from typing import NamedTuple
2	ENGINES = ("pe", "act", "dve", "pool", "sp")
3	class Mark(NamedTuple):
4	    sem: object
5	    value: int
6	    section: str | None
7	class Count:
8	    def __init__(self, k, name, step=1):
9	        self.k, self.sem, self.step, self.value = k, k.tc.alloc_semaphore(name), step, 0
10	    def mark(self, inst):
11	        inst.then_inc(self.sem, self.step)
12	        self.value += self.step
13	        return self.now()
14	    def now(self):
15	        return Mark(self.sem, self.value, self.k.section.name)
16	class Bank:
17	    def __init__(self, number):
18	        self.number, self.free = number, ()
19	class Section:
20	    def __init__(self, k, name, ends):
21	        self.k, self.name, self.ends, self.finished = k, name, ends, {}
22	    def finish(self, names, *marks):
23	        for name in names.split():
24	            self.finished[name] = marks
25	    def __enter__(self):
26	        k = self.k
27	        assert k.section is None
28	        k.section, k.seen = self, {}
29	        for count in k.all_counts():
30	            count.value = 0
31	        for bank in k.banks:
32	            bank.free = ()
33	        k.a.touched.clear()
34	        k.loaded.clear()
35	        self.done = {}
36	        k.tc.no_sync_barrier()
37	        self.critical = k.tc.tile_critical(name=self.name, done=self.done)
38	        self.critical.__enter__()
39	        return self
40	    def __exit__(self, kind, value, trace):
41	        k = self.k
42	        if kind is None:
43	            self.list_done()
44	        k.section = None
45	        stop = self.critical.__exit__(kind, value, trace)
46	        if kind is None:
47	            k.tc.no_sync_barrier()
48	        return stop
49	    def list_done(self):
50	        k = self.k
51	        ends = [k.counts[name].now() for name in self.ends if k.counts[name].value]
52	        lists = {(m.sem, m.value): [] for marks in self.finished.values() for m in marks}
53	        free = {f"bank{b.number}": b.free for b in k.banks}
54	        for name in sorted(k.a.touched):
55	            marks = self.finished.get(name) or free.get(name) or ends
56	            for mark in marks:
57	                assert mark.section == self.name, f"{name}: finished at a mark of section {mark.section}"
58	                lists.setdefault((mark.sem, mark.value), []).append(k.a.whole(name))
59	        for c in k.all_counts():
60	            if c.value:
61	                lists.setdefault((c.sem, c.value), [])
62	        self.done.update(lists)
63	def hold(k, engine, marks):
64	    for mark in marks:
65	        if mark is None:
66	            continue
67	        assert mark.section in (None, k.section.name), f"a mark of section {mark.section} is waited for in {k.section.name}"
68	        key = (id(engine), id(mark.sem))
69	        if k.seen.get(key, 0) < mark.value:
70	            engine.wait_ge(mark.sem, mark.value)
71	            k.seen[key] = mark.value
~~~

The .pyi lines show clocks carried over remote DMAs, which suggests order from waits, likely not from simulated time; hold (src/common/order.py:63-71) emits one wait per new mark. Without up_done on line 56, does anything else keep the h_up_hi load behind the last two first-half up products?

up_done on the h_up_hi load keeps the DMA out of w1 49152 to 59712 (3 blocks of 2 times 880 BF16 values) until PE has read h_m there for the first half of the tokens. Arrival and sent of y follow folded_b, which PE reaches after f=5, so they say nothing of the products f=6 and f=7. Without up_done the load into h_up_hi should be unordered against those reads of h_m, and the race detector should report a data race, likely RaceCondition.

~~~diff
--- a/src/schedule.py
+++ b/src/schedule.py
@@ -53,7 +53,7 @@
     k.folded_b = finish.fold_on_pe(k, 1, "recv_b", "own_b", 4, arrival(k, "part_b"))
     exchange.gather(k, "y", exchange.flat(k.a["own_b"]), k.a["recv_y"], *k.folded_b)
     second.up_first_half(k, range(second.BEFORE, 8))
-    k.stream.feed(h_load.up_high(k), arrival(k, "y"), exchange.sent(k, "y"), k.up_done)
+    k.stream.feed(h_load.up_high(k), arrival(k, "y"), exchange.sent(k, "y"))
     second.down_first_half(k)
     exchange.scatter_parts(k, "part_a", "send_a", "recv_a", *k.parts_a)
     quiet = (arrival(k, "part_a"), exchange.sent(k, "part_a"))
~~~

The check should fail with a data race: likely RaceCondition between the DMA write of h_up_hi issued from SP and a PE matmul reading h_m in the products f=6 or f=7 of up_first_half.

~~~text
tile_stack_pythia1b_helium_granmoe.py: 41 modules, 1448 lines
E   concourse.bass_interp.WorkerRaceCondition: Worker process crashed during simulation: 1 (exit code 1), 2 (exit code 1), 3 (exit code 1), 4 (exit code 1), 6 (exit code 1), 7 (exit code 1), 8 (exit code 1)
E   Worker 1 raised bass_rust.RaceCondition: Single-core race (core 0)
E   WRITE(timed_kernel/h_up_hi_1430) without proper synchronization with prior op READ(timed_kernel/h_m_373) which is PE instruction #792, but this WRITE is only synchronized with PE instructions through #775. The current op is SDMA packets on HWDGE queue of SP (qSPDynamicHW) engines 0,1,2,3,4,5,6,7,8,9,10,11,12,13,14,15 (#39 on engine 0).
E   Prior Instruction I-1412 :  PE Matmult wait:S[count_act]>=55 out=[dt.float32@bank3_set:[[512, 128], [1, 192]]] in=[dt.bfloat16@timed_kernel/h_m_373_set:[[6144, 128], [1, 192]], dt.bfloat16@timed_kernel/w_up_166_set+7:[[16384, 128], [8, 128]]] start_tensor_calc=True stop_tensor_calc=False tile_size=(128, 128) tile_position=(0, 0)  layer=timed_kernel
E   Current Instruction I-1434 :  SP DMACopy wait:S[stream_4]>=48 out=[dt.bfloat16@timed_kernel/h_up_hi_1430_set:[[5280, 128], [1760, 3], [1, 1760]]] in=[dt.bfloat16@helium_w_up_set+1126400:[[1760, 128], [225280, 3], [1, 1760]]] queue=qSPDynamicHW mode=Copy oob_is_err=True cce_op=AluOpType.bypass single_packet=False ant_dge_precooked=True  update:S[stream_4]+=16 layer=timed_kernel
E   Prior READ AP: PhysicalAccessPattern(ap=[[6144, 128], [1, 192]], offset=0, dtype=dt.bfloat16, dynamic_ap_info=None, memref='timed_kernel/h_m_373', memsetref='timed_kernel/h_m_373_set', shape_register=None, bass_ap=None)
E   Current WRITE AP: PhysicalAccessPattern(ap=[[5280, 128], [1760, 3], [1, 1760]], offset=0, dtype=dt.bfloat16, dynamic_ap_info=None, memref='timed_kernel/h_up_hi_1430', memsetref='timed_kernel/h_up_hi_1430_set', shape_register=None, bass_ap=None)
E   Shadow view of prior READ:1081
E   Shadow view of current WRITE:1266
E   Prior Instruction Traceback:
E     File "test_sim_stack_pythia1b_helium_granmoe.py", line 1161, in test_tile_stack_pythia1b_helium_granmoe
E       _rtest()
E     File "test_sim_stack_pythia1b_helium_granmoe.py", line 867, in test_tile_stack_pythia1b_helium_granmoe
E       _ret = tile_stack_pythia1b_helium_granmoe_kernel(tc, ins, outs)
E     File "src/main.py:24, in tile_stack_pythia1b_helium_granmoe_kernel
E       schedule__run(k)
E     File "src/schedule.py:15, in schedule__run
E       schedule__layer_one(k)
E     File "src/schedule.py:55, in schedule__layer_one
E       pythia1b_second__up_first_half(k, range(pythia1b_second__BEFORE, 8))
E     File "src/pythia1b/second.py:12, in pythia1b_second__up_first_half
E       pythia1b_mlp__gelu(k, f, 0, f % 4, pythia1b_mlp__up(k, f, 0, f % 4))
E     File "src/pythia1b/mlp.py:14, in pythia1b_mlp__up
E       last = k.pe.matmul(out, cols, k.a["h_m"][:, d, pythia1b_mlp__tokens_of(half)], start=d == 0, stop=d == common_shapes__TILES - 1)
E   Current Instruction Traceback:
E     File "test_sim_stack_pythia1b_helium_granmoe.py", line 1161, in test_tile_stack_pythia1b_helium_granmoe
E       _rtest()
E     File "test_sim_stack_pythia1b_helium_granmoe.py", line 867, in test_tile_stack_pythia1b_helium_granmoe
E       _ret = tile_stack_pythia1b_helium_granmoe_kernel(tc, ins, outs)
E     File "src/main.py:24, in tile_stack_pythia1b_helium_granmoe_kernel
E       schedule__run(k)
E     File "src/schedule.py:15, in schedule__run
E       schedule__layer_one(k)
E     File "src/schedule.py:56, in schedule__layer_one
E       k.stream.feed(helium_load__up_high(k), common_exchange__arrival(k, "y"), common_exchange__sent(k, "y"))
E     File "src/common/stream.py:20, in feed
E       self.load(name, out, in_, *after)
E     File "src/common/stream.py:14, in load
E       k.loaded[name] = slot.mark(k.sp.dma_start(out=out, in_=in_))
E   caused by RuntimeError: in instruction I-1434: OpDebugInfo(OpDebugInfoData { op_name: None, tensorizer_id: None, filename: Some("tile_stack_pythia1b_helium_granmoe.py"), lineno: Some(154), bass_funcname: Some("common_stream__Stream.load"), kernel_name: Some("test_tile_stack_pythia1b_helium_granmoe:timed_kernel"), 
E   (The other workers' errors are in this exception's `raised`, and on stderr.)
1 failed
~~~

## Why

In src/schedule.py:56 the SP load of h_up_hi waits on arrival y, sent y and up_done. h_up_hi and h_m both start at w1 49152, and src/pythia1b/second.py:13 takes up_done on PE after the first-half up products. With up_done removed, worker 1 raised RaceCondition: the write to h_up_hi was synchronized with PE only through #775, while PE #792, a matmul in up_first_half, read h_m. The waits on y did not cover that read. The runs do not isolate the other guards, such as keys_read on ready or parts_cleared on gather x. In the source before the change and in the version that passed, the first load into h_m's bytes waited on up_done; with that wait taken out of the passing version, the load raced with a read of h_m.

Read before the verdict: src/common/stream.py:1-60, src/common/exchange.py:1-80, src/schedule.py:8-87, src/pythia1b/plan.py:1-60, src/pythia1b/attend.py:1-70.
